# Will this change to a Trainium2 kernel pass its check?

The kernel runs 3 model parts in a row (pythia1b, helium, granmoe) on the 8 cores of one Trainium2 chip. It is written with Tile and Bass and kept as a source tree under src/, which a build step joins into one file. The check builds it, runs it in the instruction-level simulator with the race detector on, and compares the outputs with a reference. The source before the change passes.

## The change

~~~diff
--- a/src/granmoe/finish.py
+++ b/src/granmoe/finish.py
@@ -20,8 +20,10 @@
     return Job("z", transfers, (k.part_z,), from_root=False)
 def rows(k, bank):
     k.bank(bank)
-    k.hold(k.pe, arrival(k, "z"))
+    k.hold(k.pe, arrival(k, "z"), k.part_z)
     out = k.a.f32(bank, P, 256)
     k.hold(k.dve, add_parts(k, out, k.a["recv_z"]))
-    k.done("dve", k.dve.scalar_tensor_tensor(k.a["g_out"], out, RESIDUAL, k.a["g_rows"], ALU.mult, ALU.add))
+    k.hold(k.dve, k.residual_kept)
+    k.decoded = k.done("dve", k.dve.scalar_tensor_tensor(k.a["g_out"], out, RESIDUAL, k.a["g_rows"], ALU.mult, ALU.add))
+    k.release(bank, k.decoded)
 
--- a/src/schedule.py
+++ b/src/schedule.py
@@ -32,12 +32,12 @@
         section.finish("rows_h1", *k.pieces_h[1])
         section.finish("recv_z", k.part_z)
         section.finish("g_rows", k.residual_kept)
+        section.finish("g_out", k.decoded)
     stored(k, "rows_b", store.prompt_b)
     stored(k, "rows_a", store.prompt_a)
     stored(k, "rows_h0", store.helium_0)
     stored(k, "rows_h1", store.helium_1)
     with k.open("final"):
-        g_finish.rows(k, 0)
         exchange.all_sent(k)
     store.decoded(k)
 def finish_first(k, section):
@@ -142,7 +142,8 @@
     g_finish.residual(k, 7)
     take(rows)
     to_root(k, 1)
-    g_body.warm(k, 4)
+    g_body.warm(k, 3)
+    g_finish.rows(k, 0)
 def to_root(k, n):
     piece = row_transfer(k.a[f"rows_h{n}"][:, :OWN], k.a[f"rows_h{n}"])
     exchange.to_root(k, [exchange.Job(f"rows_h{n}", [piece], k.pieces_h[n], from_root=False)])
~~~

## Review

The change moves g_finish.rows from the section named final to a point after to_root. What does src/schedule.py hold around the section named final, and what order do the steps have?

~~~text
$ cat -n src/schedule.py | sed -n '1,80p'
1	from src.common import consts, exchange, store, vectors
2	from src.common.exchange import arrival, row_transfer, sent
3	from src.common.kit import take
4	from src.common.shapes import OWN
5	from src.granmoe import body as g_body
6	from src.granmoe import finish as g_finish
7	from src.granmoe import load as g_load
8	from src.granmoe import prepare
9	from src.granmoe import project
10	from src.helium import body as h_body
11	from src.helium import load as h_load
12	from src.helium import norm as h_norm
13	from src.pythia1b import finish, load, norm, prompt, second
14	def run(k):
15	    with k.open("constants", ends=("pool",)) as section:
16	        consts.emit(k)
17	        section.finish("ones", k.ones_made)
18	        norm.constants(k)
19	        prepare.constants(k)
20	    with k.open("first") as section:
21	        layer_one(k)
22	        finish_first(k, section)
23	    with k.open("middle") as section:
24	        forget_first(k)
25	        layer_two(k)
26	        finish_middle(k, section)
27	    with k.open("second") as section:
28	        forget_middle(k)
29	        layer_three(k, *end_of_layer_two(k))
30	        section.finish("rows_a", k.pieces_a[-1])
31	        section.finish("rows_h0", *k.pieces_h[0])
32	        section.finish("rows_h1", *k.pieces_h[1])
33	        section.finish("recv_z", k.part_z)
34	        section.finish("g_rows", k.residual_kept)
35	    stored(k, "rows_b", store.prompt_b)
36	    stored(k, "rows_a", store.prompt_a)
37	    stored(k, "rows_h0", store.helium_0)
38	    stored(k, "rows_h1", store.helium_1)
39	    with k.open("final"):
40	        g_finish.rows(k, 0)
41	        exchange.all_sent(k)
42	    store.decoded(k)
43	def finish_first(k, section):
44	    section.finish("recv_y", k.scaled)
45	    section.finish_loads("w_gate")
46	    finish_banks(k, section, *range(8))
47	    section.finish("h_sq0", k.square_sums)
48	    section.finish("x w_v w_q w_k h_a h_m w_up", k.up_done)
49	    section.finish("w_o w_down hid_a hid_b mix_t", k.down_done)
50	    section.finish("send_p", k.parts_kept)
51	    section.finish("recv_p fold_tmp own_b", k.folded_b)
52	    section.finish("x_own x_a x_b", k.residual_turned)
53	    section.finish("piece rows_b", k.pieces_b[-1])
54	    section.finish("k_past", k.keys_read)
55	    section.finish("keys_t", k.keys_repeated)
56	    section.finish("f_q f_k f_v", k.weights_folded)
57	    section.finish("y_last", k.kept)
58	    section.finish("g_x g_mix", k.cleared)
59	    section.finish("rows_2", k.small["biases"].now())
60	    section.finish_others(k.up_done)
61	    section.finish_loads("h_up_lo h_up_hi h_down g_wo")
62	def finish_middle(k, section):
63	    section.finish("h_hid h_root h_tmp0 h_tmp1", k.joined[-1])
64	    section.finish("h_down recv_x", k.now("pe"))
65	    finish_banks(k, section, 2, 3, 4, 0)
66	    section.finish("w_gate h_up_lo h_up_hi recv_y", k.gate_up_done)
67	    section.finish("h_sq0", k.root_summed)
68	    section.finish("send_x", k.shared)
69	    section.finish("send_h", k.now("dve"), k.now("act"))
70	    section.finish("recv_z", k.parts_cleared)
71	    section.finish_others(k.gate_up_done)
72	def finish_banks(k, section, *numbers):
73	    for n in numbers:
74	        section.finish(f"bank{n}", *k.banks[n].free)
75	def forget_first(k):
76	    k.residual_turned = k.square_sums = k.cleared = k.keys_repeated = None
77	def forget_middle(k):
78	    k.joined, k.parts_cleared = [None] * len(k.joined), None
79	def stored(k, rows, out, *after):
80	    with k.open(rows) as section:
~~~

Those lines show the steps of run: rows ran in the section final after four stored sections; the new place is not yet shown. What does the rest of src/schedule.py set around the new place?

~~~text
$ cat -n src/schedule.py | sed -n '79,155p'
79	def stored(k, rows, out, *after):
80	    with k.open(rows) as section:
81	        store.rows_landed(k, section, rows, *after)
82	    out(k)
83	def layer_one(k):
84	    for sp_half, act_half in zip(load.prompt(k, 0), load.prompt(k, 1)):
85	        k.stream.load(k.sp, *sp_half)
86	        k.stream.load(k.act, *act_half)
87	    vectors.load_gains(k)
88	    vectors.load_small(k)
89	    k.stream.feed(load.projections(k) + load.up(k) + load.out(k))
90	    vectors.load_own(k)
91	    k.stream.feed(g_load.projections(k) + g_load.keys(k))
92	    prompt.projections(k, prompt.front(k))
93	    k.stream.feed(h_load.gate(k), k.k_filled)
94	    prompt.attention_and_up(k)
95	    k.hold(k.pool, k.softmax_done)
96	    project.clear(k)
97	    second.up_first_half(k, range(2))
98	    second.prepare_on_dve(k)
99	    take(second.down(k, "b", range(16)))
100	    second.send_parts(k, "b")
101	    second.turn_keys(k)
102	    second.up_first_half(k, range(2, 8))
103	    second.gather_half_b(k)
104	    up = h_load.up_low(k)
105	    k.stream.feed(up[:3], sent(k, "part_b"))
106	    k.stream.feed(up[3:], arrival(k, "y"), sent(k, "y"))
107	    k.stream.feed(h_load.up_high(k) + h_load.down(k) + g_load.output(k), k.up_done)
108	    prepare.repeat_keys(k)
109	    project.keep_residual(k)
110	    half_a = second.down(k, "a", range(16))
111	    take(half_a, 6)
112	    k.pieces_b = second.turn_rows(k, "b", k.folded_b)
113	    second.send_rows(k, "b", *k.pieces_b, arrival(k, "y"))
114	    prepare.load_library(k)
115	    for n in range(2):
116	        take(half_a, 2)
117	        h_norm.squares(k, n)
118	    take(half_a)
119	    second.send_parts(k, "a", arrival(k, "y"))
120	    h_norm.scale_input(k)
121	    h_norm.add_squares(k)
122	def layer_two(k):
123	    h_body.gate_and_up(k)
124	    exchange.signal(k, "gated", "recv_h0 recv_h1 rows_h0 rows_h1", k.gate_up_done)
125	    h_body.decoded_parts(k)
126	    exchange.gather(k, "x", k.a["send_x"], k.a["recv_x"], k.shared, arrival(k, "read"))
127	def end_of_layer_two(k):
128	    k.stream.feed(g_load.values(k))
129	    folded_a, sort = finish.fold(k, "a"), prepare.sort_values(k)
130	    take(sort, 3)
131	    take(h_body.down_lane(k, 0))
132	    h_body.send_lane(k, 0)
133	    lane_1 = h_body.down_lane(k, 1)
134	    take(lane_1, 2)
135	    second.rows_a(k, folded_a)
136	    return lane_1, sort
137	def layer_three(k, lane_1, sort):
138	    rows = g_body.decode(k, lane_1, sort)
139	    exchange.to_root(k, [g_finish.parts(k)])
140	    take(rows, 1)
141	    to_root(k, 0)
142	    g_finish.residual(k, 7)
143	    take(rows)
144	    to_root(k, 1)
145	    g_body.warm(k, 4)
146	def to_root(k, n):
147	    piece = row_transfer(k.a[f"rows_h{n}"][:, :OWN], k.a[f"rows_h{n}"])
148	    exchange.to_root(k, [exchange.Job(f"rows_h{n}", [piece], k.pieces_h[n], from_root=False)])
~~~

The first lines of src/schedule.py showed the order of the sections, and g_finish is src/granmoe/finish.py. What do the functions of that file wait for, write and release?

~~~text
$ cat -n src/granmoe/finish.py | sed -n '1,40p'
1	from src.common.exchange import Job, arrival
2	from src.common.fold import add_parts
3	from src.common.kit import ALU
4	from src.common.shapes import P
5	from src.granmoe.config import PADDED, RESIDUAL, SEQS
6	def residual(k, bank):
7	    k.bank(bank)
8	    out = k.a.bf16(bank, P, 2, 128)
9	    for i in range(4):
10	        for j in range(2):
11	            last = k.pe.transpose(out[PADDED * i : PADDED * (i + 1), j, :], k.a["g_x"][:, 2 * i + j, :], k.a["ident"])
12	    k.hold(k.dve, k.done("pe", last))
13	    k.residual_kept = k.done("dve", k.dve.tensor_copy(k.a["g_rows"].rearrange("p (q j) -> p j q", j=2), out))
14	    k.release(bank, k.residual_kept)
15	def parts(k):
16	    transfers = []
17	    for first in (0, 2 * PADDED):
18	        rows = slice(first, first + PADDED + SEQS)
19	        transfers.append((lambda rank, rows=rows: k.a["recv_z"][rows, rank, :], k.a["recv_z"][rows, 0, :]))
20	    return Job("z", transfers, (k.part_z,), from_root=False)
21	def rows(k, bank):
22	    k.bank(bank)
23	    k.hold(k.pe, arrival(k, "z"))
24	    out = k.a.f32(bank, P, 256)
25	    k.hold(k.dve, add_parts(k, out, k.a["recv_z"]))
26	    k.done("dve", k.dve.scalar_tensor_tensor(k.a["g_out"], out, RESIDUAL, k.a["g_rows"], ALU.mult, ALU.add))
~~~

The file src/granmoe/finish.py shows that rows waits on PE for arrival z; the diff adds a wait for k.part_z there, and a later one for k.residual_kept on DVE. Where do the names hold, bank, release, done, part_z, g_out, g_rows and recv_z stand in all of src?

~~~text
$ grep -rnE 'def (hold|bank|release|done|open|finish|finish_others|finish_loads|now|arrival|sent|to_root|all_sent|add_parts|f32|bf16|warm|decoded)\b|part_z|g_out|g_rows|recv_z|parts_cleared|residual_kept|\.decoded\b' src
src/schedule.py:33:        section.finish("recv_z", k.part_z)
src/schedule.py:34:        section.finish("g_rows", k.residual_kept)
src/schedule.py:42:    store.decoded(k)
src/schedule.py:70:    section.finish("recv_z", k.parts_cleared)
src/schedule.py:78:    k.joined, k.parts_cleared = [None] * len(k.joined), None
src/schedule.py:146:def to_root(k, n):
src/common/warm.py:2:def warm(k, count, bank=0):
src/common/kit.py:20:    def open(self, name, ends=("pe", "act", "dve")):
src/common/kit.py:22:    def hold(self, engine, *marks):
src/common/kit.py:24:    def done(self, engine, inst):
src/common/kit.py:30:    def now(self, engine):
src/common/kit.py:32:    def bank(self, number):
src/common/kit.py:35:    def release(self, number, *marks):
src/common/arena.py:42:    def f32(self, bank, parts, *dims):
src/common/arena.py:46:    def bf16(self, bank, parts, *dims):
src/common/order.py:14:    def now(self):
src/common/order.py:25:    def finish(self, names, *marks):
src/common/order.py:28:    def finish_others(self, mark):
src/common/order.py:31:    def finish_loads(self, names):
src/common/order.py:72:def hold(k, engine, marks):
src/common/fold.py:3:def add_parts(k, out, recv):
src/common/exchange.py:24:def to_root(k, jobs):
src/common/exchange.py:47:def all_sent(k):
src/common/exchange.py:52:def arrival(k, name):
src/common/exchange.py:54:def sent(k, name):
src/common/store.py:18:def decoded(k):
src/common/store.py:20:        (k.act, k.sp)[i // 2].dma_start(out=k.outs[2][:, 256 * i : 256 * i + 256], in_=k.a["g_out"][PADDED * i : PADDED * i + SEQS, :])
src/granmoe/body.py:25:    k.part_z = attend.output(k, 6, mixed)
src/granmoe/body.py:30:def warm(k, count):
src/granmoe/plan.py:18:    ("recv_z", "w3", 32768, (P, 8, 256), BF16, "gate_up", "final"),
src/granmoe/plan.py:35:    ("g_rows", "w1", SMALL + 3584, (P, 256), F32, "hdown", "final"),
src/granmoe/plan.py:36:    ("g_out", "w1", SMALL + 4608, (P, 256), BF16, "hdown", "final"),
src/granmoe/finish.py:13:    k.residual_kept = k.done("dve", k.dve.tensor_copy(k.a["g_rows"].rearrange("p (q j) -> p j q", j=2), out))
src/granmoe/finish.py:14:    k.release(bank, k.residual_kept)
src/granmoe/finish.py:19:        transfers.append((lambda rank, rows=rows: k.a["recv_z"][rows, rank, :], k.a["recv_z"][rows, 0, :]))
src/granmoe/finish.py:20:    return Job("z", transfers, (k.part_z,), from_root=False)
src/granmoe/finish.py:25:    k.hold(k.dve, add_parts(k, out, k.a["recv_z"]))
src/granmoe/finish.py:26:    k.done("dve", k.dve.scalar_tensor_tensor(k.a["g_out"], out, RESIDUAL, k.a["g_rows"], ALU.mult, ALU.add))
src/granmoe/prepare.py:39:    k.parts_cleared = k.settle("pool", k.pool.memset(k.a["recv_z"], 0.0))
src/granmoe/attend.py:77:    kept = k.done("act", k.act.copy(k.a["recv_z"][:, 0, :], out))
~~~

The grep gave the definitions and showed that g_finish.rows reads recv_z and g_rows. What do hold, done, bank, release and open in src/common/kit.py do?

~~~text
$ cat -n src/common/kit.py | sed -n '1,60p'
1	from itertools import islice
2	from concourse import mybir
3	from src.common.order import ENGINES, Bank, Count, Section, hold
4	from src.common.stream import Stream
5	ALU = mybir.AluOpType
6	ACT = mybir.ActivationFunctionType
7	class Kit:
8	    def __init__(self, tc, arena, ins, outs):
9	        self.tc, self.nc, self.a, self.ins, self.outs = tc, tc.nc, arena, ins, outs
10	        self.pe, self.act, self.dve = tc.nc.tensor, tc.nc.scalar, tc.nc.vector
11	        self.pool, self.sp = tc.nc.gpsimd, tc.nc.sync
12	        self.counts = {name: Count(self, "count_" + name) for name in ENGINES}
13	        self.banks = [Bank(b) for b in range(8)]
14	        self.section, self.seen = None, {}
15	        self.stream = Stream(self)
16	        self.small = {name: Count(self, "small_" + name, step=16) for name in ("gains", "trig", "biases", "rest")}
17	        self.loaded, self.ports = {}, {}
18	    def all_counts(self):
19	        return [*self.counts.values(), *self.stream.slots, *self.small.values()]
20	    def open(self, name, ends=("pe", "act", "dve")):
21	        return Section(self, name, ends)
22	    def hold(self, engine, *marks):
23	        hold(self, engine, marks)
24	    def done(self, engine, inst):
25	        return self.counts[engine].mark(inst)
26	    def settle(self, engine, inst):
27	        mark = self.done(engine, inst)
28	        self.hold(getattr(self, engine), mark)
29	        return mark
30	    def now(self, engine):
31	        return self.counts[engine].now()
32	    def bank(self, number):
33	        self.hold(self.pe, *self.banks[number].free)
34	        self.banks[number].free = ()
35	    def release(self, number, *marks):
36	        self.banks[number].free += marks
37	def take(steps, n=99):
38	    for _ in islice(steps, n):
39	        pass
~~~

The grep named src/common/order.py as the place of finish, finish_others and hold. How do sections pass their marks to the ends of tiles, and what happens to a tile that is named by finish or left out?

~~~text
$ cat -n src/common/order.py | sed -n '1,80p'
1	from typing import NamedTuple
2	ENGINES = ("pe", "act", "dve", "pool", "sp")
3	class Mark(NamedTuple):
4	    sem: object
5	    value: int
6	    section: str | None
7	class Count:
8	    def __init__(self, k, name, step=1):
9	        self.k, self.sem, self.step, self.value = k, k.tc.alloc_semaphore(name), step, 0
10	    def mark(self, inst):
11	        inst.then_inc(self.sem, self.step)
12	        self.value += self.step
13	        return self.now()
14	    def now(self):
15	        return Mark(self.sem, self.value, self.k.section.name)
16	class Bank:
17	    def __init__(self, number):
18	        self.number, self.free = number, ()
19	class Past(dict):
20	    def __missing__(self, name):
21	        return None
22	class Section:
23	    def __init__(self, k, name, ends):
24	        self.k, self.name, self.ends, self.finished = k, name, ends, {}
25	    def finish(self, names, *marks):
26	        for name in names.split():
27	            self.finished[name] = marks
28	    def finish_others(self, mark):
29	        rest = [name for name in self.k.a.touched if name not in self.finished and not name.startswith("bank")]
30	        self.finish(" ".join(rest), mark)
31	    def finish_loads(self, names):
32	        for name in names.split():
33	            self.finished[name] = self.k.stream.marks(name)
34	    def __enter__(self):
35	        k = self.k
36	        assert k.section is None
37	        k.section, k.seen = self, {}
38	        for count in k.all_counts():
39	            count.value = 0
40	        for bank in k.banks:
41	            bank.free = ()
42	        k.a.touched.clear()
43	        k.loaded = Past()
44	        self.done = {}
45	        k.tc.no_sync_barrier()
46	        self.critical = k.tc.tile_critical(name=self.name, done=self.done)
47	        self.critical.__enter__()
48	        return self
49	    def __exit__(self, kind, value, trace):
50	        k = self.k
51	        if kind is None:
52	            self.list_done()
53	        k.section = None
54	        stop = self.critical.__exit__(kind, value, trace)
55	        if kind is None:
56	            k.tc.no_sync_barrier()
57	        return stop
58	    def list_done(self):
59	        k = self.k
60	        ends = [k.counts[name].now() for name in self.ends if k.counts[name].value]
61	        lists = {(m.sem, m.value): [] for marks in self.finished.values() for m in marks}
62	        free = {f"bank{b.number}": b.free for b in k.banks}
63	        for name in sorted(k.a.touched):
64	            marks = self.finished.get(name) or free.get(name) or ends
65	            for mark in marks:
66	                assert mark.section == self.name, f"{name}: finished at a mark of section {mark.section}"
67	                lists.setdefault((mark.sem, mark.value), []).append(k.a.whole(name))
68	        for c in k.all_counts():
69	            if c.value:
70	                lists.setdefault((c.sem, c.value), [])
71	        self.done.update(lists)
72	def hold(k, engine, marks):
73	    for mark in marks:
74	        if mark is None:
75	            continue
76	        assert mark.section in (None, k.section.name), f"a mark of section {mark.section} is waited for in {k.section.name}"
77	        key = (id(engine), id(mark.sem))
78	        if k.seen.get(key, 0) < mark.value:
79	            engine.wait_ge(mark.sem, mark.value)
80	            k.seen[key] = mark.value
~~~

The grep named src/common/exchange.py lines 24 to 54 for to_root, all_sent, arrival and sent. Which semaphores count the arrival of z, and at which value does each wait stand?

~~~text
$ cat -n src/common/exchange.py | sed -n '1,70p'
1	from typing import NamedTuple
2	from concourse.libnrt import PhysicalAddress
3	from concourse.replica_groups import get_dma_mask_from_physical, logical_to_physical_core_id
4	from src.common.order import Mark
5	from src.common.shapes import CORES, OWN
6	NODE_CORES, ALL_ENGINES = 128, 16
7	class Port:
8	    def __init__(self, k, name):
9	        self.arrived, self.sent = (k.tc.alloc_semaphore(f"{kind}_{name}") for kind in ("arrived", "sent"))
10	        self.total, self.own = 0, k.pool.remote_dma_broadcast_local_sem_inc
11	def _open(k, name, after):
12	    port = k.ports[name] = Port(k, name)
13	    k.hold(k.pool, *after)
14	    return port
15	def _send(k, name, out, in_, after, **pattern):
16	    port = _open(k, name, after)
17	    inst = k.pool.remote_dma_broadcast_einops(out, in_, port.arrived, port.sent, **pattern)
18	    port.total = inst.ins.remote_sem_inc()
19	class Job(NamedTuple):
20	    name: str
21	    transfers: list
22	    after: tuple
23	    from_root: bool = True
24	def to_root(k, jobs):
25	    ports = [Port(k, job.name) for job in jobs]
26	    for port, job in zip(ports, jobs):
27	        senders = range(0 if job.from_root else 1, CORES)
28	        port.total, port.own = sum(_engines(r) for r in senders) * len(job.transfers), ALL_ENGINES * len(job.transfers)
29	        k.ports[job.name] = port
30	    for arm in k.pool.switch_core_id(n=NODE_CORES):
31	        rank = arm.logical % CORES
32	        root = PhysicalAddress.from_phys(logical_to_physical_core_id(arm.logical - rank))
33	        mask = get_dma_mask_from_physical(arm.pa.phys, root.phys)
34	        assert mask.bit_count() == _engines(rank)
35	        for port, job in zip(ports, jobs):
36	            for mark in job.after:
37	                k.pool.wait_ge(mark.sem, mark.value)
38	            sent = 0
39	            if rank or job.from_root:
40	                for to, source in job.transfers:
41	                    k.pool.remote_dma(to(rank), source, port.arrived, port.sent, root.pnc, root.rid, mask)
42	                    sent += _engines(rank)
43	            if rank:
44	                k.pool.sem_inc(port.arrived, port.total)
45	            if sent < port.own:
46	                k.pool.sem_inc(port.sent, port.own - sent)
47	def all_sent(k):
48	    for name in k.ports:
49	        k.hold(k.pool, sent(k, name))
50	def _engines(rank):
51	    return ALL_ENGINES if rank < CORES // 2 else 8
52	def arrival(k, name):
53	    return Mark(k.ports[name].arrived, k.ports[name].total, None)
54	def sent(k, name):
55	    return Mark(k.ports[name].sent, k.ports[name].own, None)
56	def signal(k, name, buffers, *after):
57	    port = _open(k, name, after)
58	    inst = k.pool.remote_sem_update_broadcast(port.arrived, port.sent, release=[k.a[buffer] for buffer in buffers.split()])
59	    port.total = inst.ins.remote_sem_inc()
60	def scatter(k, name, send, recv, *after):
61	    _send(k, name, recv, send, after, rearrange="R p S t -> S p R t")
62	def lane_of(ap, lane):
63	    return ap.rearrange("p (i j) t -> p j i t", j=2)[:, lane]
64	def both_lanes(ap):
65	    return ap.rearrange("p (i j) t -> p i (j t)", j=2)
66	def gather(k, name, mine, every, *after):
67	    _send(k, name, every, mine, after, repeat="R p f -> S p R f")
68	def row_transfer(piece, rows):
69	    return lambda rank: rows[:, rank * OWN : (rank + 1) * OWN], piece
~~~

The grep named src/granmoe/body.py lines 25 and 30 for k.part_z and warm. What does decode order before rows, and which banks does it and warm use?

~~~text
$ cat -n src/granmoe/body.py | sed -n '1,60p'
1	from src.common.kit import take
2	from src.common.warm import warm_wide
3	from src.granmoe import attend, project
4	from src.helium import body as h_body
5	from src.helium import finish as h_finish
6	def decode(k, lane_1, sort):
7	    k.act.preload_act_table_set("natural_log_exp_and_others")
8	    lane_0 = h_finish.fold(k)
9	    squared = project.inputs(k, 6)
10	    take(lane_1, 2)
11	    project.root(k, 5, squared)
12	    project.keep(k, 7, project.products(k, 7))
13	    take(sort)
14	    take(lane_1, 2)
15	    found = attend.top(k, 6, attend.scores(k, 6))
16	    take(lane_1)
17	    h_body.send_lane(k, 1)
18	    powers = attend.powers(k, 6, found)
19	    warm(k, 2)
20	    take(lane_0, 2)
21	    attend.sums(k, (5, 7), powers)
22	    mixed = attend.mix(k, 1)
23	    take(lane_0)
24	    warm(k, 1)
25	    k.part_z = attend.output(k, 6, mixed)
26	    warm(k, 4)
27	    rows = h_finish.rows(k, (2, 3), 5)
28	    take(rows, 1)
29	    return rows
30	def warm(k, count):
31	    warm_wide(k, count, 0, k.a["g_wo"][:, 0, :512])
~~~

The grep named src/common/fold.py line 3 for add_parts. Which engine writes bank 0 in it, what does it return and which tiles does it read?

~~~text
$ cat -n src/common/fold.py | sed -n '1,40p'
1	from src.common.kit import ALU
2	from src.common.shapes import CORES, P
3	def add_parts(k, out, recv):
4	    for r in range(CORES):
5	        last = k.pe.matmul(out, k.a["ident"], recv[:, r, :], start=r == 0, stop=r == CORES - 1)
6	    return k.done("pe", last)
7	def sum_parts(k, recv):
8	    width = recv.shape[-1]
9	    tmp = k.a["fold_tmp"][:, :, :width]
10	    pairs = recv.rearrange("p (q r) t -> p q r t", r=2)
11	    k.hold(k.dve, k.now("dve"))
12	    yield k.settle("dve", k.dve.tensor_tensor(tmp, pairs[:, 0], pairs[:, 1], ALU.add))
13	    for q in range(2, CORES // 2):
14	        yield k.settle("dve", k.dve.tensor_tensor(tmp, tmp, pairs[:, q], ALU.add))
15	    yield k.settle("dve", k.dve.tensor_tensor(tmp[:, 0, :], tmp[:, 0, :], tmp[:, 1, :], ALU.add))
16	def to_rows(k, own, pieces, bank, engines, *ready):
17	    n, one = pieces[0][0].stop - pieces[0][0].start, len(set(engines)) == 1
18	    banks = [bank if one else bank + m for m in range(len(pieces))]
19	    for b in set(banks):
20	        k.bank(b)
21	    k.hold(k.pe, *ready)
22	    outs = [k.a.bf16(bank, n, len(pieces), 2, P)[:, m] if one else k.a.bf16(banks[m], n, 2, P) for m in range(len(pieces))]
23	    turned, marks = [], []
24	    for (tokens, _), out in zip(pieces, outs):
25	        for j in range(2):
26	            last = k.pe.transpose(out[:, j, :], own[:, j, tokens], k.a["ident"])
27	        turned.append(k.done("pe", last))
28	    for m, (_, piece) in enumerate(pieces):
29	        on, copy = (k.dve, k.dve.tensor_copy) if engines[m] == "dve" else (k.act, k.act.copy)
30	        k.hold(on, turned[-1 if one else m])
31	        marks.append(k.done(engines[m], copy(piece.rearrange("p (q j) -> p j q", j=2), outs[m])))
32	    for b in set(banks):
33	        k.release(b, marks[-1] if one else marks[banks.index(b)])
34	    return marks
~~~

The files showed that final keeps no counted instruction after the change, so list_done may produce an empty map; and that g_out, g_rows, recv_z and bank 0 are now touched in second. The users of bank 0 in the section second also lie in helium. Which lines of src/helium take or release a bank?

~~~text
$ grep -rnE '\.bank\(|\.release\(|to_rows\(|f32\(|bf16\(|bank' src/helium
src/helium/down.py:10:def product(k, d, bank, hidden):
src/helium/down.py:12:        k.bank(bank)
src/helium/down.py:14:    out = k.a.f32(bank, P, HALF)[:, tokens]
src/helium/down.py:19:def last_tokens(k, bank, hidden):
src/helium/down.py:21:        k.bank(bank)
src/helium/down.py:22:    out = _last(k, bank)
src/helium/down.py:29:def _last(k, bank):
src/helium/down.py:30:    return k.a.f32(bank, P, SHARED, HALF - FIRST)
src/helium/down.py:31:def keep_last(k, bank, filled):
src/helium/down.py:33:    k.shared = k.done("act", k.act.copy(k.a["send_x"].rearrange("p (d t) -> p d t", d=SHARED), _last(k, bank)))
src/helium/down.py:35:    k.release(bank, k.done("dve", k.dve.tensor_copy(k.a["send_h"][:, :SHARED, FIRST:], _last(k, bank))))
src/helium/down.py:36:def keep_part(k, d, bank, filled):
src/helium/down.py:39:    k.release(bank, k.done("act", k.act.copy(k.a["send_h"][:, d, tokens], k.a.f32(bank, P, HALF)[:, tokens])))
src/helium/body.py:33:        bank = DOWN_BANKS[(n + 7 * lane) % 4]
src/helium/body.py:34:        down.keep_part(k, d, bank, down.product(k, d, bank, range(HID_TILES)))
src/helium/norm.py:27:def root(k, bank):
src/helium/norm.py:28:    k.bank(bank)
src/helium/norm.py:30:    out = k.a.f32(bank, P, HALF)
src/helium/norm.py:36:    k.release(bank, k.root_ready)
src/helium/finish.py:13:def rows(k, banks, bank):
src/helium/finish.py:15:    _sum_and_turn(k, 0, banks[0])
src/helium/finish.py:17:    k.bank(bank)
src/helium/finish.py:19:    out = k.a.bf16(bank, ROWS, 2, P)
src/helium/finish.py:25:    k.release(bank, k.pieces_h[1][0])
src/helium/finish.py:27:    _sum_and_turn(k, 1, banks[1])
src/helium/finish.py:29:def _sum_and_turn(k, n, bank):
src/helium/finish.py:30:    k.bank(bank)
src/helium/finish.py:32:    out, tokens = k.a.f32(bank, ROWS, P), slice(ROWS * n, ROWS * (n + 1))
src/helium/finish.py:39:    k.release(bank, kept)
src/helium/gate_up.py:16:        k.bank(BANKS[f])
src/helium/gate_up.py:17:    out = k.a.f32(BANKS[f], tile_rows(f), 2, HALF)[:, which, :]
src/helium/gate_up.py:29:    scaled = k.done("dve", k.dve.tensor_tensor(tmp, k.a.f32(BANKS[f], rows, 2, HALF), root, ALU.mult))
src/helium/gate_up.py:30:    k.release(BANKS[f], scaled)
~~~

The bank grep shows each user in helium paired with a release; bank 0 waits are closed by k.bank. The first grep named src/granmoe/attend.py line 77 for a write of recv_z, and src/granmoe/body.py line 25 takes part_z from attend.output with bank 6. Which engine makes part_z, and what touches recv_z there?

~~~text
$ cat -n src/granmoe/attend.py | sed -n '52,80p'
52	        k.release(bank, ready)
53	def mix(k, bank):
54	    k.bank(bank)
55	    k.hold(k.pe, *k.values_made)
56	    out, p = k.a.f32(bank, P, 48), k.a["g_p"]
57	    for pair in range(PAIRS):
58	        for lane in range(LANES):
59	            v, weights = k.a["v_past"][:, lane, P * pair : P * (pair + 1)], p[:ROWS, lane, 4 * pair : 4 * pair + 4]
60	            last = k.pe.matmul(out[:, 4 * pair : 4 * pair + 4], v, weights, start=lane == 0, stop=lane == LANES - 1)
61	    tmp = k.a["g_tmp"]
62	    k.hold(k.dve, k.done("pe", last), k.now("dve"))
63	    added = k.settle("dve", k.dve.tensor_tensor(tmp[:, 2, :], tmp[:, 1, :], out, ALU.add))
64	    k.release(bank, added)
65	    mixed = k.a["g_mix"][:, :PAIRS].rearrange("p r a g -> p (r a g)")
66	    return k.done("dve", k.dve.tensor_tensor(mixed, tmp[:, 2, :], tmp[:, 0, :], ALU.mult))
67	def output(k, bank, mixed):
68	    k.bank(bank)
69	    k.hold(k.pe, mixed)
70	    out = k.a.f32(bank, P, 256)
71	    for i in range(4):
72	        for g in range(2):
73	            weights = k.a["g_mix"][:, :, :, g].rearrange("p r a -> p (r a)")
74	            rows, w = out[PADDED * i : PADDED * (i + 1), :], k.a["g_wo"][:, g, 256 * i : 256 * i + 256]
75	            last = k.pe.matmul(rows, weights, w, start=g == 0, stop=g == 1)
76	    k.hold(k.act, k.done("pe", last))
77	    kept = k.done("act", k.act.copy(k.a["recv_z"][:, 0, :], out))
78	    k.release(bank, kept)
79	    return kept
~~~

The bank grep named helium's DOWN_BANKS at src/helium/body.py line 33, whose body is not yet read. Do all its down lanes release bank 0 before warm and g_finish.rows take it in the section second, and where does the clearing of recv_z stand?

~~~text
$ cat -n src/helium/body.py | sed -n '1,40p'
1	from src.common import exchange
2	from src.common.exchange import arrival, sent
3	from src.granmoe import prepare
4	from src.helium import down, gate_up, norm
5	from src.helium.config import HID_TILES
6	ROOT_BANK = 1
7	DOWN_BANKS = (2, 3, 4, 0)
8	def gate_and_up(k):
9	    k.joined, k.gated = [None] * HID_TILES, [None] * HID_TILES
10	    k.act.preload_act_table_set("natural_log_exp_and_others")
11	    prepare.clear_parts(k)
12	    for f in range(HID_TILES):
13	        gate_up.product(k, f, 0)
14	        if f == 1:
15	            norm.root(k, ROOT_BANK)
16	            k.act.preload_act_table_set("silu_and_others")
17	            exchange.signal(k, "read", "recv_x", k.root_summed)
18	    for f in range(HID_TILES):
19	        filled = gate_up.product(k, f, 1)
20	        gate_up.scale(k, f, filled)
21	        gate_up.join(k, f)
22	    k.gate_up_done = k.now("pe")
23	def decoded_parts(k):
24	    k.hold(k.act, sent(k, "part_a"))
25	    k.hold(k.dve, sent(k, "part_a"))
26	    down.last_tokens(k, ROOT_BANK, range(6))
27	    down.product(k, 0, DOWN_BANKS[-1], range(6))
28	    filled = down.last_tokens(k, ROOT_BANK, range(6, 7))
29	    down.keep_last(k, ROOT_BANK, filled)
30	    down.keep_part(k, 0, DOWN_BANKS[-1], down.product(k, 0, DOWN_BANKS[-1], range(6, 7)))
31	def down_lane(k, lane):
32	    for n, d in enumerate(range(2 - lane, 16, 2)):
33	        bank = DOWN_BANKS[(n + 7 * lane) % 4]
34	        down.keep_part(k, d, bank, down.product(k, d, bank, range(HID_TILES)))
35	        yield
36	def send_lane(k, lane):
37	    send = exchange.lane_of(k.a["send_h"], lane)
38	    exchange.scatter(k, f"part_h{lane}", send, k.a[f"recv_h{lane}"], k.now("act"), arrival(k, "gated"))
~~~

The body of down_lane shows keep_part directly after each product, with release in src/helium/down.py line 39, so bank 0 is released before warm; clear_parts runs before the signal read. No line read settles how Tile treats the empty done map of final. Does the changed kernel pass?

## Verdict

1. The change runs g_finish.rows at the end of second instead of in final, on PE and DVE.
2. recv_z: slot 0 is written by ACT (src/granmoe/attend.py line 77). The finish mark of second formerly ordered this write before PE; now the added hold on part_z does. On the root the arrival of z does not cover slot 0, so the hold is needed. Remote slots keep the arrival wait.
3. g_rows: DVE writes and reads it; the added hold on residual_kept orders both.
4. g_out: store.decoded waits through finish g_out at decoded.
5. Bank 0: down lanes release it before warm; add_parts writes it on PE; DVE reads after the PE mark; the release marks it decoded.
6. recv_z still finishes at part_z, before the PE read. This is untrue, but no later section writes it.
7. Deadlock: PE waits last, after all its work for pieces_h. The z sends need each core's part_z, not this wait; other ranks increment arrival themselves.
8. Open: final now hands Tile an empty done map. The body has Pool waits and no tensor, so this likely builds. It weighs most, and the outcome is likely a pass.

Forecast: passes.

## The check

~~~text
tile_stack_pythia1b_helium_granmoe.py: 42 modules, 1706 lines
Relative error of output 0 in the simulator: 4.123e-03
Relative error of output 1 in the simulator: 4.884e-03
Relative error of output 2 in the simulator: 4.925e-03
1 passed
~~~

## What the pass rests on

The check answered that the changed kernel passes, so an empty done map in final did not refuse the build. The root sends no z itself, so its arrival count cannot cover slot 0 of recv_z. Does the kernel fail when the hold on part_z alone is taken away?

The hold of PE on k.part_z in src/granmoe/finish.py orders the ACT copy into slot 0 of recv_z (src/granmoe/attend.py line 77) before the matmuls of add_parts. On the root, arrival z counts the sends of ranks 1 to 7 and not the root's own copy, and Tile does not order the instructions of second's body against one another. Without the hold PE can read slot 0 with no order after the ACT write, so the race detector should report a RaceCondition on recv_z between ACT and PE on the root.

~~~diff
--- a/src/granmoe/finish.py
+++ b/src/granmoe/finish.py
@@ -20,7 +20,7 @@
     return Job("z", transfers, (k.part_z,), from_root=False)
 def rows(k, bank):
     k.bank(bank)
-    k.hold(k.pe, arrival(k, "z"), k.part_z)
+    k.hold(k.pe, arrival(k, "z"))
     out = k.a.f32(bank, P, 256)
     k.hold(k.dve, add_parts(k, out, k.a["recv_z"]))
     k.hold(k.dve, k.residual_kept)
~~~

Likely a data race: the run should stop with a RaceCondition on recv_z, between the ACT copy into slot 0 and a PE matmul of add_parts, on worker 1, the root.

~~~text
tile_stack_pythia1b_helium_granmoe.py: 42 modules, 1706 lines
E   concourse.bass_interp.WorkerRaceCondition: Worker process crashed during simulation: 1 (exit code 1)
E   Worker 1 raised bass_rust.RaceCondition: Single-core race (core 0)
E   READ(timed_kernel/recv_z_2869) without proper synchronization with prior op WRITE(timed_kernel/recv_z_2869) which is Activation instruction #143, but this READ is only synchronized with Activation instructions through #142.
E   Prior Instruction I-4647 : ACT TensorCopy wait:S[count_pool]>=15 out=[dt.bfloat16@timed_kernel/recv_z_2869_set:[[2048, 128], [1, 256]]] in=[dt.float32@bank6_set:[[512, 128], [1, 256]]]  update:S[count_act]++1 layer=timed_kernel
E   Current Instruction I-6750 :  PE Matmult wait:S[count_pool]>=15 out=[dt.float32@bank0_set:[[512, 128], [1, 256]]] in=[dt.bfloat16@timed_kernel/recv_z_2869_set:[[2048, 128], [1, 256]], dt.bfloat16@timed_kernel/ident_99_set:[[128, 128], [1, 128]]] start_tensor_calc=True stop_tensor_calc=False tile_size=(128, 128) tile_position=(0, 0)  layer=timed_kernel
E   Prior WRITE AP: PhysicalAccessPattern(ap=[[2048, 128], [1, 256]], offset=0, dtype=dt.bfloat16, dynamic_ap_info=None, memref='timed_kernel/recv_z_2869', memsetref='timed_kernel/recv_z_2869_set', shape_register=None, bass_ap=None)
E   Current READ AP: PhysicalAccessPattern(ap=[[2048, 128], [1, 256]], offset=0, dtype=dt.bfloat16, dynamic_ap_info=None, memref='timed_kernel/recv_z_2869', memsetref='timed_kernel/recv_z_2869_set', shape_register=None, bass_ap=None)
E   Shadow view of prior WRITE:2153
E   Shadow view of current READ:2153
E   Prior Instruction Traceback:
E     File "test_sim_stack_pythia1b_helium_granmoe.py", line 1161, in test_tile_stack_pythia1b_helium_granmoe
E       _rtest()
E     File "test_sim_stack_pythia1b_helium_granmoe.py", line 867, in test_tile_stack_pythia1b_helium_granmoe
E       _ret = tile_stack_pythia1b_helium_granmoe_kernel(tc, ins, outs)
E     File "src/main.py:23, in tile_stack_pythia1b_helium_granmoe_kernel
E       schedule__run(k)
E     File "src/schedule.py:29, in schedule__run
E       schedule__layer_three(k, *schedule__end_of_layer_two(k))
E     File "src/schedule.py:138, in schedule__layer_three
E       rows = granmoe_body__decode(k, lane_1, sort)
E     File "src/granmoe/body.py:25, in granmoe_body__decode
E       k.part_z = granmoe_attend__output(k, 6, mixed)
E     File "src/granmoe/attend.py:77, in granmoe_attend__output
E       kept = k.done("act", k.act.copy(k.a["recv_z"][:, 0, :], out))
E   Current Instruction Traceback:
E     File "test_sim_stack_pythia1b_helium_granmoe.py", line 1161, in test_tile_stack_pythia1b_helium_granmoe
E       _rtest()
E     File "test_sim_stack_pythia1b_helium_granmoe.py", line 867, in test_tile_stack_pythia1b_helium_granmoe
E       _ret = tile_stack_pythia1b_helium_granmoe_kernel(tc, ins, outs)
E     File "src/main.py:23, in tile_stack_pythia1b_helium_granmoe_kernel
E       schedule__run(k)
E     File "src/schedule.py:29, in schedule__run
E       schedule__layer_three(k, *schedule__end_of_layer_two(k))
E     File "src/schedule.py:146, in schedule__layer_three
E       granmoe_finish__rows(k, 0)
E     File "src/granmoe/finish.py:25, in granmoe_finish__rows
E       k.hold(k.dve, common_fold__add_parts(k, out, k.a["recv_z"]))
E     File "src/common/fold.py:5, in common_fold__add_parts
E       last = k.pe.matmul(out, k.a["ident"], recv[:, r, :], start=r == 0, stop=r == common_shapes__CORES - 1)
E   caused by RuntimeError: in instruction I-6750: OpDebugInfo(OpDebugInfoData { op_name: None, tensorizer_id: None, filename: Some("tile_stack_pythia1b_helium_granmoe.py"), lineno: Some(896), bass_funcname: Some("common_fold__add_parts"), kernel_name: Some("test_tile_stack_pythia1b_helium_granmoe:timed_kernel"), 
1 failed
~~~

## Why

In the changed kernel, add_parts reads recv_z on PE inside the section second, where ACT also copies the core's own part into slot 0 (src/granmoe/attend.py line 77). The hold on k.part_z in src/granmoe/finish.py places PE behind that copy. On the root, arrival z counts sends from the other ranks. With this hold alone removed, worker 1 raised a RaceCondition: PE was synchronized with Activation through #142, while the copy is #143. The changed kernel passed. The runs do not isolate the hold on k.residual_kept, the finish mark of g_out or the release of bank 0.

In these runs, arrival z alone left the root's own slot unordered, while versions that also tied the read to part_z, by the finish mark of second before the change or by a hold after it, passed.

Read before the verdict: src/schedule.py:1-80, src/schedule.py:79-155, src/granmoe/finish.py:1-40, src/common/kit.py:1-60, src/common/order.py:1-80, src/common/exchange.py:1-70, src/granmoe/body.py:1-60, src/common/fold.py:1-40, src/granmoe/attend.py:52-80, src/helium/body.py:1-40.
